# Will this change to a Trainium2 kernel pass its check?

The kernel runs 4 model parts in a row (eva02, gmlpl, whispd, pythia410) on the 8 cores of one Trainium2 chip. It is written with Tile and Bass and kept as a source tree under src/, which a build step joins into one file. The check builds it, runs it in the instruction-level simulator with the race detector on, and compares the outputs with a reference. The source before the change passes.

## The change

~~~diff
--- a/src/common/warm.py
+++ b/src/common/warm.py
@@ -17,14 +17,16 @@
     def add(self, cost, work):
         self.left.append((cost, work))
     def idle(self, s, n):
-        while self.left and self.left[0][0] <= n:
-            cost, work = self.left.pop(0)
-            wait(self.env.nc.tensor, s.bank7)
-            s.bank7 = work(s)
-            s.keep(s.bank7, *self.env.arena.homes([BANK]))
-            n -= cost
-        warm(self.env, s, self.k, n)
+        fits = bool(self.left) and self.left[0][0] <= n
+        warm(self.env, s, self.k, n - self.left[0][0] if fits else n)
+        if fits:
+            self.piece(s)
+    def piece(self, s):
+        _, work = self.left.pop(0)
+        wait(self.env.nc.tensor, s.bank7)
+        s.bank7 = work(s)
+        s.keep(s.bank7, *self.env.arena.homes([BANK]))
     def rest(self, s, n):
         for _ in range(min(n, len(self.left))):
-            self.idle(s, self.left[0][0])
+            self.piece(s)
 
--- a/src/eva02/front.py
+++ b/src/eva02/front.py
@@ -45,6 +45,8 @@
         s.keep(u, p.csx)
     def columns(self):
         nc, p, s = self.env.nc, self.p, self.s
+        self.done.append(s.dve(nc.vector.tensor_copy(p.ga[:], p.ga16[:])))
+        s.keep(self.done[-1], p.ga16)
         ct = p.cols.turn(self.env, self.k.ident, s)
         wait(nc.vector, ct)
         self.bq8 = s.dve(nc.vector.tensor_scalar(out=p.bq8[:], in0=p.cols("b_q"), scalar1=0.125, scalar2=None, op0=Alu.mult))
@@ -56,7 +58,7 @@
     nc, a = env.nc, env.arena
     turned = [None] * c.KT
     def block(kt, i):
-        tr = nc.tensor.transpose(a.bank16(kt, c.TOKENS)[:, i * 128:(i + 1) * 128], p.xn[i][:, kt * 128:(kt + 1) * 128], k.ident[:])
+        tr = nc.tensor.transpose(a.bank16(kt, c.TOKENS)[:, i * 128:(i + 1) * 128], p.xn[i][:, kt::c.KT], k.ident[:])
         if i == c.SLOTS - 1:
             turned[kt] = s.pe(tr)
     for i in range(c.SLOTS):
@@ -69,7 +71,7 @@
         block(c.KT - 1, i)
     ready = []
     for kt in range(c.KT):
-        ps, g, b = a.bank16(kt, c.TOKENS), p.cols("g_a", kt), p.cols("b_a", kt)
+        ps, g, b = a.bank16(kt, c.TOKENS), p.ga[:, 0, kt:kt + 1], p.ga[:, 1, kt:kt + 1]
         if kt in ON_ACT:
             wait(nc.scalar, turned[kt], banks_free)
             ready.append(s.act(nc.scalar.activation(out=p.ht[:, kt, :], in_=ps, func=Act.Identity, scale=g, bias=b)))
@@ -77,6 +79,7 @@
             wait(nc.vector, turned[kt])
             ready.append(s.dve(nc.vector.tensor_scalar(out=p.ht[:, kt, :], in0=ps, scalar1=g, scalar2=b, op0=Alu.mult, op1=Alu.add)))
     s.keep(turned[-1], *p.x, *p.xn)
+    s.keep(ready, p.ga)
     return ready
 def keys_queries(env, s, p, w, ready):
     nc, a = env.nc, env.arena
--- a/src/eva02/load.py
+++ b/src/eva02/load.py
@@ -4,10 +4,11 @@
     return ap.rearrange("(k p) n -> p k n", p=128)
 def first(env, p, stream):
     s, x = env.src, env.src("eva02_x")
-    w = {n: [(t, t[:], by_k(s("eva02_w_" + n)))] for t, n in ((p.wk, "k"), (p.wq, "q"), (p.wv, "v"))}
+    w = {n: [(t, t[:], s("eva02_w_" + n).rearrange("(p k) n -> p k n", p=128))] for t, n in ((p.wk, "k"), (p.wq, "q"), (p.wv, "v"))}
     tables = [(p.cs, p.cs[:, i], s("eva02_" + n).rearrange("(s p) e -> p s e", p=128)) for i, n in enumerate(("cos", "sin"))]
     stream.load(*[[(p.x[i], p.x[i][:], x[tile * 128:(tile + 1) * 128, :])] for i, tile in enumerate(c.ORDER)], w["v"])
-    stream.load(tables, p.cols.loads(), w["k"], w["q"], queue="act")
+    gains = [(p.ga16, p.ga16[:, i], s("eva02_" + n).rearrange("(p k) -> p k", p=128)) for i, n in enumerate(("g_a", "b_a"))]
+    stream.load(gains, tables, w["k"], w["q"], p.cols.loads(), queue="act")
 def second(env, p, stream):
     s, me = env.src, env.rank_on(env.nc.sync)
     stream.load([(p.wo, p.wo[:], s("eva02_w_o"))], p.cols2.loads())
--- a/src/eva02/plan.py
+++ b/src/eva02/plan.py
@@ -12,6 +12,8 @@
         self.wk, self.wq, self.wv = (t(f"e_w{n}", [128, c.KT, c.COLS]) for n in "kqv")
         self.cs = t("e_cs", [128, 2, c.SLOTS, 32])
         self.csx = t("e_csx", [128, 2, c.SLOTS, 128])
+        self.ga16 = t("e_ga16", [128, 2, c.KT])
+        self.ga = t("e_ga", [128, 2, c.KT], F32)
         self.raw = t("e_rawk", [128, c.TOKENS])
         self.ln1 = [NormBuffers(a["front"], f"e_ln1_{i}", 128, c.D, k.power) for i in range(c.SLOTS)]
         a["front"].rewind()
@@ -38,7 +40,7 @@
         self.pt = [t(f"e_pt{i}", [128, c.TOKENS]) for i in range(2)]
         self.wo = t("e_wo", [128, c.D])
         self.w = {w: Wave(env, a["wave_" + w], k, w) for w in c.WAVES}
-        self.cols = Columns(env, a["main"], "e", 2, [(n, s("eva02_" + n), 128) for n in ("g_a", "b_a", "b_q", "b_k", "b_v")])
+        self.cols = Columns(env, a["main"], "e", 2, [(n, s("eva02_" + n), 128) for n in ("b_q", "b_k", "b_v")])
 class Wave:
     def __init__(self, env, zone, k, w):
         t, n, own = zone.take, len(c.WAVES[w]), c.own_rows(w)
--- a/src/schedule.py
+++ b/src/schedule.py
@@ -89,7 +89,7 @@
     with meet(env, "a", w.xb[:]) as m:
         whisp.enter_rows(env, k, w, g.bout, 0)
         m.gather(w.y1[:], whisp.TO_ALL)
-    whisp.source_rest(env, 16)
+    whisp.pieces(env, 16)
     wload.output_weights(env, w, stream)
     with meet(env, "a", w.mg[:]) as m:
         whisp.self_attend(env, k, w)
@@ -136,7 +136,7 @@
         m.scatter(gb.part[:], a=16)
     pcache.tables(env, q)
     eva.columns(env, k, q.cols)
-    whisp.source_rest(env, 6)
+    whisp.pieces(env, 6)
     with meet(env, "a", q.land[:, 0, :]) as m:
         pythia.tokens(env, k, q, w.y)
         m.scatter(q.part[:], whisp.TO_OWNERS, a=pc.OWN)
--- a/src/whispd/steps.py
+++ b/src/whispd/steps.py
@@ -7,7 +7,7 @@
 from src.whispd.block import back, heads_t, norm_sum, turn
 TO_OWNERS = "R (S a) n -> S (R a) n"
 TO_ALL = "R a n -> S (R a) n"
-def source_rest(env, n):
+def pieces(env, n):
     with Section(env, "pieces") as s:
         env.fill.rest(s, n)
 def enter_rows(env, k, p, bias, pair, idle=0):
~~~

## Review

Nothing has been printed yet beyond the change itself, which touches warm.py, front.py, load.py, plan.py, schedule.py and steps.py. How does src/eva02/front.py order the uses of p.cols, the tensors it keeps and the blocks it transposes?

~~~text
$ cat -n src/eva02/front.py | sed -n '1,80p'
1	from concourse.mybir import AluOpType as Alu
2	from concourse.mybir import ActivationFunctionType as Act
3	from src.common.norm import row_apply, row_stats
4	from src.common.section import wait
5	from src.common.warm import warm
6	from src.eva02 import config as c
7	ON_ACT = (1, 3, 5)
8	HALF = c.TOKENS // 2
9	def norm(env, s, p, beside):
10	    nc, out = env.nc, []
11	    for i in range(c.SLOTS):
12	        buf = p.ln1[i]
13	        t = row_stats(env, s, buf, p.x[i][:], c.EPS)
14	        if i < c.SLOTS - 1:
15	            wait(nc.vector, buf.aggregated)
16	            u = s.dve(nc.vector.tensor_scalar(out=buf.mv[:, 0:1], in0=buf.mv[:, 0:1], scalar1=-1.0, scalar2=None, op0=Alu.mult))
17	            wait(nc.gpsimd, t, u)
18	            t = s.pool(nc.gpsimd.tensor_tensor(out=buf.mv[:, 0:1], in0=buf.mv[:, 0:1], in1=buf.mv[:, 1:2], op=Alu.mult))
19	            wait(nc.scalar, t)
20	            out.append(s.act(nc.scalar.activation(out=p.xn[i][:], in_=p.x[i][:], func=Act.Identity, scale=buf.mv[:, 1:2], bias=buf.mv[:, 0:1])))
21	            s.keep(out[-1], buf.mv)
22	        else:
23	            out.append(row_apply(env, s, buf, p.xn[i][:], p.x[i][:], t))
24	        if i in beside:
25	            beside[i]()
26	    return out
27	class Tables:
28	    def __init__(self, env, s, p, k):
29	        self.env, self.s, self.p, self.k, self.done = env, s, p, k, []
30	    def expand(self):
31	        nc, p, s = self.env.nc, self.p, self.s
32	        for i in range(2):
33	            for two in range(2):
34	                dst = p.csx[:, i].rearrange("p s (h e two) -> p s h e two", h=c.HEADS, two=2)[:, :, :, :, two]
35	                src = p.cs[:, i].unsqueeze(2).to_broadcast([128, c.SLOTS, c.HEADS, 32])
36	                t = s.pool(nc.gpsimd.tensor_copy(dst, src))
37	            wait(nc.tensor, t)
38	            ps = self.env.arena.bank16(i, c.TOKENS)
39	            for slot in range(c.SLOTS):
40	                tr = nc.tensor.transpose(ps[:, slot * 128:(slot + 1) * 128], p.csx[:, i, c.ORDER[slot], :], self.k.ident[:])
41	            u = s.pe(tr)
42	            wait(nc.scalar, u)
43	            self.done.append(s.act(nc.scalar.copy((p.cos, p.sin)[i][:], ps)))
44	        s.keep(t, p.cs)
45	        s.keep(u, p.csx)
46	    def columns(self):
47	        nc, p, s = self.env.nc, self.p, self.s
48	        ct = p.cols.turn(self.env, self.k.ident, s)
49	        wait(nc.vector, ct)
50	        self.bq8 = s.dve(nc.vector.tensor_scalar(out=p.bq8[:], in0=p.cols("b_q"), scalar1=0.125, scalar2=None, op0=Alu.mult))
51	        pairs = p.rot[:].rearrange("p (e two) -> p e two", two=2)
52	        ident = self.k.ident[:].rearrange("p (e two) -> p e two", two=2)
53	        nc.vector.tensor_scalar_mul(pairs[:, :, 0], ident[:, :, 1], -1.0)
54	        self.done.append(s.dve(nc.vector.tensor_copy(pairs[:, :, 1], ident[:, :, 0])))
55	def turn(env, s, p, k, normed, banks_free):
56	    nc, a = env.nc, env.arena
57	    turned = [None] * c.KT
58	    def block(kt, i):
59	        tr = nc.tensor.transpose(a.bank16(kt, c.TOKENS)[:, i * 128:(i + 1) * 128], p.xn[i][:, kt * 128:(kt + 1) * 128], k.ident[:])
60	        if i == c.SLOTS - 1:
61	            turned[kt] = s.pe(tr)
62	    for i in range(c.SLOTS):
63	        wait(nc.tensor, normed[i], banks_free if i == 0 else None)
64	        for kt in range(c.KT - 1):
65	            block(kt, i)
66	        if i < c.SLOTS - 1:
67	            warm(env, s, k, 3)
68	    for i in range(c.SLOTS):
69	        block(c.KT - 1, i)
70	    ready = []
71	    for kt in range(c.KT):
72	        ps, g, b = a.bank16(kt, c.TOKENS), p.cols("g_a", kt), p.cols("b_a", kt)
73	        if kt in ON_ACT:
74	            wait(nc.scalar, turned[kt], banks_free)
75	            ready.append(s.act(nc.scalar.activation(out=p.ht[:, kt, :], in_=ps, func=Act.Identity, scale=g, bias=b)))
76	        else:
77	            wait(nc.vector, turned[kt])
78	            ready.append(s.dve(nc.vector.tensor_scalar(out=p.ht[:, kt, :], in0=ps, scalar1=g, scalar2=b, op0=Alu.mult, op1=Alu.add)))
79	    s.keep(turned[-1], *p.x, *p.xn)
80	    return ready
~~~

front.py imports wait from src/common/section.py and calls on a section for its keeps. What do keep, dve, act and the end of a section do about waits and releases?

~~~text
$ cat -n src/common/section.py | sed -n '1,59p'
1	from collections import namedtuple
2	Tick = namedtuple("Tick", "line n")
3	class Line:
4	    def __init__(self, tc, name, step=1):
5	        self.sem, self.step, self.n = tc.alloc_semaphore(name), step, 0
6	    def mark(self, inst):
7	        inst.then_inc(self.sem, self.step)
8	        self.n += self.step
9	        return Tick(self, self.n)
10	    @property
11	    def now(self):
12	        return Tick(self, self.n)
13	def flat(ticks):
14	    for t in ticks:
15	        if isinstance(t, (list, tuple)) and not isinstance(t, Tick):
16	            yield from flat(t)
17	        elif t is not None:
18	            yield t
19	def wait(engine, *ticks):
20	    top = {}
21	    for t in flat(ticks):
22	        if t.n > top.get(t.line, 0):
23	            top[t.line] = t.n
24	    for line, n in top.items():
25	        engine.wait_ge(line.sem, n)
26	class Section:
27	    def __init__(self, env, name):
28	        self.env, self.name, self.done = env, name, {}
29	        self.lines, self.kept, self.bank7 = env.lines, {}, None
30	    def __enter__(self):
31	        for line in self.lines.values():
32	            line.n = 0
33	        self.guard = self.env.tc.tile_critical(name=self.name, done=self.done)
34	        self.guard.__enter__()
35	        return self
36	    def __exit__(self, *error):
37	        if error[0] is None:
38	            for (_, line), (tensor, n) in self.kept.items():
39	                self.done.setdefault((line.sem, n), []).append(tensor[:])
40	            for line in self.lines.values():
41	                if line.n:
42	                    self.done.setdefault((line.sem, line.n), [])
43	        return self.guard.__exit__(*error)
44	    def pe(self, inst):
45	        return self.lines["pe"].mark(inst)
46	    def act(self, inst):
47	        return self.lines["act"].mark(inst)
48	    def dve(self, inst):
49	        return self.lines["dve"].mark(inst)
50	    def pool(self, inst):
51	        return self.lines["pool"].mark(inst)
52	    def now(self, name):
53	        return self.lines[name].now
54	    def keep(self, ticks, *tensors):
55	        for tick in flat([ticks]):
56	            for tensor in tensors:
57	                key = tensor.name, tick.line
58	                if tick.n > self.kept.get(key, (None, 0))[1]:
59	                    self.kept[key] = tensor, tick.n
~~~

Section.keep stores one count per tensor and line, and __exit__ in section.py lines 37 to 43 hands the counts with tensor views to the critical section. Of the callers of the fill, the printed lines showed only the rest in the diff of whispd/steps.py. Where in src/schedule.py do eva02's front, the loads and the source pieces stand in the order of the program?

~~~text
$ cat -n src/schedule.py | sed -n '1,80p'
1	from concourse import mybir
2	from concourse.mybir import dt
3	from src.common.constants import Constants
4	from src.common.env import Env
5	from src.common.exchange import SPREAD, STATS, meet
6	from src.common.stream import Stream
7	from src.common.warm import Fill
8	from src.eva02 import config as ec
9	from src.eva02 import load as eload
10	from src.eva02 import steps as eva
11	from src.eva02.attention import Pipeline
12	from src.eva02.plan import Plan as EvaPlan
13	from src.gmlpl import config as gc
14	from src.gmlpl import load as gload
15	from src.gmlpl import steps as gmlp
16	from src.gmlpl.plan import Plan as GmlpPlan
17	from src.pythia410 import cache as pcache
18	from src.pythia410 import config as pc
19	from src.pythia410 import load as pload
20	from src.pythia410 import steps as pythia
21	from src.pythia410.plan import Plan as PythiaPlan
22	from src.whispd import config as wc
23	from src.whispd import enter as wenter
24	from src.whispd import load as wload
25	from src.whispd import steps as whisp
26	from src.whispd.source import Source
27	from src.whispd.plan import Plan as WhispPlan
28	ZONES = (("const", 1792), ("front", 43520), ("main", 22528), ("wave_a", 33920), ("wave_b", 44288), ("side", 58496), ("link", 8192))
29	ORDERED = {mybir.EngineType.PE, mybir.EngineType.Activation, mybir.EngineType.DVE, mybir.EngineType.Pool}
30	TO_DRAM = "R (b a) d -> S b (R a) d"
31	def program(env, k, stream, e, g, w, q):
32	    ea, eb, ga, gb = e.w["a"], e.w["b"], g.w["a"], g.w["b"]
33	    pa, pb = Pipeline(env, e, k, "a", 2), Pipeline(env, e, k, "b", 2)
34	    e.cols2.clear(env)
35	    w.cols.clear(env)
36	    eload.first(env, e, stream)
37	    wload.mask(env, w)
38	    eload.second(env, e, stream)
39	    wload.source(env, w, stream)
40	    eva.project(env, k, e)
41	    eload.third(env, e, stream)
42	    eva.columns(env, k, e.cols2, w.cols)
43	    Source(env, w, k, env.fill)
44	    with meet(env, "a", ea.land[:]) as m:
45	        eva.attend(env, pa)
46	        m.scatter(ea.part[:], a=16)
47	    k.select(env)
48	    with meet(env, "a", ea.rows[:]) as m:
49	        eva.attend(env, pb, 4)
50	        eva.own_rows(env, k, e, "a", pb)
51	        m.gather(ea.xn[:], SPREAD, a=16)
52	    with meet(env, "b", eb.land[:]) as m:
53	        eva.attend(env, pb)
54	        m.scatter(eb.part[:], a=16)
55	    with meet(env, "a", ea.st_all[:]) as m:
56	        eva.gate(env, k, e, "a")
57	        m.gather(ea.st_rows[:], STATS)
58	    gload.weights(env, g, stream, after=ea.ht)
59	    with meet(env, "b", eb.rows[:]) as m:
60	        eva.own_rows(env, k, e, "b", 2)
61	        m.gather(eb.xn[:], SPREAD, a=16)
62	    with meet(env, "a", ea.land[:]) as m:
63	        eva.down(env, k, e, "a", idle=4)
64	        m.scatter(ea.part[:], a=16)
65	    wload.attention_weights(env, w, stream, after=ea.mv)
66	    eva.gate(env, k, e, "b", [0])
67	    with meet(env, "a", ga.rows[:], env.y0[0:2]) as m:
68	        eva.finish(env, k, e, "a", 2)
69	        gmlp.norm_rows(env, g, "a", ea.out)
70	        m.gather(ga.xn[:], SPREAD, a=16)
71	        m.gather(ea.out[:], TO_DRAM, a=16)
72	    eva.gate(env, k, e, "b", [1])
73	    gmlp.ahead(env, k, g)
74	    with meet(env, "a", ga.st_all[:]) as m:
75	        gmlp.project_in(env, k, g, "a", main=False)
76	        m.gather(ga.st_rows[:], STATS)
77	    wload.ffn_weights(env, w, stream, after=ga.ht)
78	    wenter.residual_rows(env, w)
79	    eva.store(env, ea)
80	    gmlp.project_main(env, k, g, "a")
~~~

The first part of schedule.py runs eload.first, eva.project, then eva.columns, and gives Source the env.fill. The hazards so far are the order of ga16, ga and the reads in turn, the bank7 use in the pieces, and the transposed layout. What does src/eva02/steps.py pass as banks_free, and in what order does it run columns, turn and values?

~~~text
$ cat -n src/eva02/steps.py | sed -n '1,80p'
1	from src.common import shared_stats
2	from src.common.rows import turn_slots
3	from src.common.section import Section, wait
4	from src.common.warm import warm
5	from src.eva02 import config as c
6	from src.eva02 import ffn, front, own
7	def project(env, k, p):
8	    pairs, a = env.arena.pairs, env.arena
9	    w, wb = p.w["a"], p.w["b"]
10	    with Section(env, "eva_front") as s:
11	        tabs = front.Tables(env, s, p, k)
12	        warm(env, s, k, 10)
13	        normed = front.norm(env, s, p, {1: tabs.expand, 2: tabs.columns})
14	        ready = front.turn(env, s, p, k, normed, tabs.done)
15	        raw, qraw = front.keys_queries(env, s, p, w, ready)
16	        kr = front.Rotation(env, s, p, p.raw[:], p.kk[:], slice(0, c.TOKENS), a.pair(2, front.HALF), p.turnsin[0][:])
17	        qa = front.Rotation(env, s, p, w.raw[:], w.q[:], slice(0, 256), a.bank(3, 256), p.turnsin[1][:, :256])
18	        qb = front.Rotation(env, s, p, wb.raw[:], wb.q[:], slice(256, 640), a.bank(1, 384), p.turnsin[0][:, :384])
19	        qa.swap(qraw, ready)
20	        kr.swap(raw, ready)
21	        qbraw = front.queries(env, s, p, wb, 0, raw, None)
22	        kr.cosine(raw, on_pool=True)
23	        qa.cosine(qraw)
24	        qa.sine()
25	        kr.sine()
26	        qa.add()
27	        kr.add()
28	        vdone = front.values(env, s, p, None, ready)
29	        qb.swap(qbraw)
30	        qb.cosine(qbraw)
31	        qb.sine(kr.done)
32	        qb.add()
33	        s.keep(kr.done, p.raw, p.kk)
34	        s.keep(qa.done, w.raw, w.q)
35	        s.keep(qb.done, wb.raw, wb.q)
36	        s.keep(s.now("pe"), p.ht, p.wk, p.wq, p.wv, p.rot, k.ident)
37	        s.keep(vdone, p.v, pairs[3], pairs[4])
38	        s.keep([qb.read, qbraw], pairs[0])
39	        s.keep([qa.read, qraw], pairs[1])
40	        s.keep(kr.read, pairs[2])
41	        s.keep(qb.done, *p.turnsin, p.cos, p.sin, p.cols.cols)
42	        s.keep(vdone, p.cols.cols, p.bq8)
43	def columns(env, k, *sets):
44	    with Section(env, "columns") as s:
45	        free = None
46	        for cols in sets:
47	            wait(env.nc.tensor, free)
48	            free = cols.turn(env, k.ident, s)
49	            s.keep(free, cols.cols, env.arena.pairs[3])
50	def attend(env, pipe, rounds=None):
51	    with Section(env, "eva_attend") as s:
52	        pipe.use(s)
53	        pipe.run(rounds) if rounds else pipe.finish()
54	def own_rows(env, k, p, wave, pair, idle=0):
55	    with Section(env, f"eva_own_{wave}") as s:
56	        env.fill.idle(s, idle)
57	        own.after_attention(env, s, p, k, p.w[wave], pair if isinstance(pair, int) else pair.take()[0])
58	def gate(env, k, p, wave, slots=None, idle=0):
59	    w, pairs = p.w[wave], env.arena.pairs
60	    slots = range(w.n) if slots is None else slots
61	    with Section(env, f"eva_gate_{wave}") as s:
62	        env.fill.idle(s, idle)
63	        ready = None
64	        if 0 in slots:
65	            ready = turn_slots(env, s, k, w.rows, w.ht, (4, 5, 6), p.cols2, "g_m", "b_m", (1, 3, 5))
66	            s.keep(ready[-3:], pairs[2], pairs[3])
67	            s.keep(ready, p.cols2.cols)
68	        used = {}
69	        for i in slots:
70	            used[i] = ffn.gate_slot(env, s, p, k, w, i, i % 2, ready if i == slots[0] else None, used.get(i - 2, [None])[0])
71	        if w.n - 1 in slots:
72	            t = shared_stats.turn_out(env, s, k, w.hst, w.st_rows, 6, used[w.n - 1][1], ready)
73	            s.keep(t, pairs[3])
74	def down(env, k, p, wave, slots=None, idle=0):
75	    w, pairs = p.w[wave], env.arena.pairs
76	    slots = range(w.n) if slots is None else slots
77	    with Section(env, f"eva_down_{wave}") as s:
78	        env.fill.idle(s, idle)
79	        ready = None
80	        if 0 in slots:
~~~

Of the rest of schedule.py, from line 81 on, only the context of the diff has been printed; the change renames source_rest at two places in them. Where do the pieces stand against the meets and tables there, and which other uses of env.fill does the rest of the program hold?

~~~text
$ cat -n src/schedule.py | sed -n '81,160p'
81	    with meet(env, "b", eb.st_all[:]) as m:
82	        eva.gate(env, k, e, "b", [2])
83	        m.gather(eb.st_rows[:], STATS)
84	    with meet(env, "a", w.land[:, 0, :], ga.land[:]) as m:
85	        gmlp.mix(env, k, g, "a")
86	        m.scatter(g.part3[:], whisp.TO_OWNERS, a=wc.OWN)
87	        gmlp.partials(env, k, g, "a")
88	        m.scatter(ga.part[:], a=16)
89	    with meet(env, "a", w.xb[:]) as m:
90	        whisp.enter_rows(env, k, w, g.bout, 0)
91	        m.gather(w.y1[:], whisp.TO_ALL)
92	    whisp.source_rest(env, 16)
93	    wload.output_weights(env, w, stream)
94	    with meet(env, "a", w.mg[:]) as m:
95	        whisp.self_attend(env, k, w)
96	        m.gather(w.mix[:], STATS)
97	    pload.attention_weights(env, q, stream, after=w.mixt)
98	    with meet(env, "b", eb.land[:]) as m:
99	        eva.down(env, k, e, "b", [0])
100	        eva.down(env, k, e, "b", [1, 2])
101	        m.scatter(eb.part[:], a=16)
102	    with meet(env, "a", w.pays[:], env.y1[0:2]) as m:
103	        whisp.cross_attend(env, k, w)
104	        m.scatter(w.pay[:], "R (S a) n -> S a R n", a=wc.OWN)
105	        gmlp.finish(env, k, g, "a", ea.out, 1)
106	        m.gather(ga.out[:], TO_DRAM, a=16)
107	    gmlp.store(env, ga)
108	    pload.keys(env, q, stream, pcache.CHUNKS, after=w.fm)
109	    with meet(env, "a", w.xn[:]) as m:
110	        whisp.join(env, k, w)
111	        m.gather(w.xn2[:], whisp.TO_ALL)
112	    pcache.clear(env, q)
113	    with meet(env, "b", gb.rows[:], env.y0[2:5]) as m:
114	        eva.finish(env, k, e, "b", 1)
115	        gmlp.norm_rows(env, g, "b", eb.out)
116	        m.gather(gb.xn[:], SPREAD, a=16)
117	        m.gather(eb.out[:], TO_DRAM, a=16)
118	    pload.values(env, q, stream, after=w.cmixt)
119	    pload.rows(env, q, stream)
120	    pload.ffn_weights(env, q, stream)
121	    pcache.pieces(env, q, k, env.fill, pcache.CHUNKS)
122	    with meet(env, "a", w.land[:, 0, :]) as m:
123	        whisp.feed_forward(env, k, w)
124	        m.scatter(w.pd[:], whisp.TO_OWNERS, a=wc.OWN)
125	    eva.store(env, eb)
126	    with meet(env, "b", gb.st_all[:]) as m:
127	        gmlp.project_in(env, k, g, "b", main=False)
128	        m.gather(gb.st_rows[:], STATS)
129	    with meet(env, "a", w.y[:]) as m:
130	        whisp.finish(env, k, w)
131	        m.gather(w.y2own[:], whisp.TO_ALL)
132	    gmlp.project_main(env, k, g, "b")
133	    with meet(env, "b", gb.land[:]) as m:
134	        gmlp.mix(env, k, g, "b")
135	        gmlp.partials(env, k, g, "b")
136	        m.scatter(gb.part[:], a=16)
137	    pcache.tables(env, q)
138	    eva.columns(env, k, q.cols)
139	    whisp.source_rest(env, 6)
140	    with meet(env, "a", q.land[:, 0, :]) as m:
141	        pythia.tokens(env, k, q, w.y)
142	        m.scatter(q.part[:], whisp.TO_OWNERS, a=pc.OWN)
143	    with meet(env, "b", env.y1[2:4]) as m:
144	        gmlp.finish(env, k, g, "b", eb.out, 1)
145	        m.gather(gb.out[:], TO_DRAM, a=16)
146	    whisp.store(env, w)
147	    with meet(env, "a", q.y[:]) as m:
148	        pythia.finish(env, k, q)
149	        m.gather(q.yown[:], whisp.TO_ALL)
150	    gmlp.store(env, gb)
151	    pythia.store(env, q)
152	def run(tc, ins, outs):
153	    env = Env(tc, ins, outs, ZONES)
154	    nc = env.nc
155	    env.y0 = nc.dram_tensor("y0_all", [ec.SLOTS, 128, ec.D], dt.bfloat16)
156	    env.y1 = nc.dram_tensor("y1_all", [gc.TILES, 128, gc.D], dt.bfloat16)
157	    with tc.manual_schedule(engines=ORDERED):
158	        k = Constants(env, env.arena["const"])
159	        stream, env.fill = Stream(env), Fill(env, k)
160	        e, g = EvaPlan(env, k), GmlpPlan(env, k)
~~~

Section.bank7 starts as None in section.py line 29, and nothing printed has shown the old Fill in full. What do warm and Fill in src/common/warm.py write, wait for and keep around bank 7?

~~~text
$ cat -n src/common/warm.py | sed -n '1,29p'
1	from src.common.section import wait
2	BANK = 7
3	def warm(env, s, k, n):
4	    if n <= 0:
5	        return None
6	    from_ident = k.ident[:].unsqueeze(1).to_broadcast([128, 4, 128])
7	    wait(env.nc.tensor, s.bank7)
8	    s.bank7 = None
9	    for _ in range(n):
10	        mm = env.nc.tensor.matmul(env.arena.bank(BANK), lhsT=k.ident[:], rhs=from_ident, start=True, stop=True)
11	    t = s.pe(mm)
12	    s.keep(t, k.ident, *env.arena.homes([BANK]))
13	    return t
14	class Fill:
15	    def __init__(self, env, k):
16	        self.env, self.k, self.left = env, k, []
17	    def add(self, cost, work):
18	        self.left.append((cost, work))
19	    def idle(self, s, n):
20	        while self.left and self.left[0][0] <= n:
21	            cost, work = self.left.pop(0)
22	            wait(self.env.nc.tensor, s.bank7)
23	            s.bank7 = work(s)
24	            s.keep(s.bank7, *self.env.arena.homes([BANK]))
25	            n -= cost
26	        warm(self.env, s, self.k, n)
27	    def rest(self, s, n):
28	        for _ in range(min(n, len(self.left))):
29	            self.idle(s, self.left[0][0])
~~~

warm.py line 7 makes the tensor engine wait for s.bank7, and the new idle leaves the tick of the piece behind without a warm after it. schedule.py line 43 calls Source with env.fill, but its lines did not show the work of a piece. Which banks, tiles, waits and ticks does a piece of src/whispd/source.py use, and which costs does it add?

~~~text
$ cat -n src/whispd/source.py | sed -n '1,53p'
1	from concourse.mybir import ActivationFunctionType as Act
2	from src.common.section import wait
3	from src.common.warm import BANK
4	from src.whispd import config as c
5	class Source:
6	    def __init__(self, env, p, k, fill):
7	        self.env, self.nc, self.p, self.k = env, env.nc, p, k
8	        self.section, self.turned = None, None
9	        for kt in range(c.KT):
10	            fill.add(4, lambda s, kt=kt: self.turn(s, kt))
11	        for g in range(len(c.GROUPS)):
12	            for h in range(2):
13	                fill.add(5, lambda s, g=g, h=h: self.keys(s, g, h))
14	        for i in range(c.ST):
15	            fill.add(3, lambda s, i=i: self.values(s, i))
16	    def turn(self, s, kt):
17	        nc, p = self.nc, self.p
18	        ps = self.env.arena.bank16(BANK, c.SRC)
19	        for i in range(c.ST):
20	            tr = nc.tensor.transpose(ps[:, i * 128:(i + 1) * 128], p.mem[:, i, kt * 128:(kt + 1) * 128], self.k.ident[:])
21	        t = s.pe(tr)
22	        wait(nc.scalar, t)
23	        self.section, self.turned = s, s.act(nc.scalar.copy(p.memt[:, kt, :], ps))
24	        s.keep(t, p.mem, self.k.ident)
25	        s.keep(self.turned, p.memt)
26	        return self.turned
27	    def ready(self, s):
28	        wait(self.nc.tensor, self.turned if self.section is s else None)
29	    def keys(self, s, g, h):
30	        nc, p, (x, m) = self.nc, self.p, c.GROUPS[g]
31	        ps, cols = self.env.arena.bank(BANK, 384, m), slice(h * 384, (h + 1) * 384)
32	        self.ready(s)
33	        for kt in range(c.KT):
34	            mm = nc.tensor.matmul(ps, lhsT=p.wckv[:, kt, 0, x:x + m], rhs=p.memt[:, kt, cols], start=kt == 0, stop=kt == c.KT - 1)
35	        t = s.pe(mm)
36	        wait(nc.scalar, t)
37	        u = s.act(nc.scalar.activation(out=p.ckt[g][:, cols], in_=ps, func=Act.Identity, bias=p.cols(f"b_ck{g}")))
38	        s.keep(t, p.wckv, p.memt)
39	        s.keep(u, p.ckt[g], p.cols.cols)
40	        return u
41	    def values(self, s, i):
42	        nc, p = self.nc, self.p
43	        ps = self.env.arena.bank(BANK, c.COLS)
44	        self.ready(s)
45	        nc.tensor.matmul(ps, lhsT=self.k.ones[:], rhs=p.bv[:, 1, :], start=True, stop=False)
46	        for kt in range(c.KT):
47	            mm = nc.tensor.matmul(ps, lhsT=p.memt[:, kt, i * 128:(i + 1) * 128], rhs=p.wckv[:, kt, 1, :], start=False, stop=kt == c.KT - 1)
48	        t = s.pe(mm)
49	        wait(nc.scalar, t)
50	        u = s.act(nc.scalar.copy(p.cv[:, i, :], ps))
51	        s.keep(t, p.memt, p.wckv, self.k.ones, p.bv)
52	        s.keep(u, p.cv)
53	        return u
~~~

source.py adds pieces of cost 4, 5 and 3, and the new Fill.idle does one piece after the warming where the old one did as many as fit before it. Which idle callers and arguments does src/ hold?

~~~text
$ grep -rnE 'fill\.|idle=|\.left' src
src/gmlpl/steps.py:16:        env.fill.idle(s, 12)
src/gmlpl/steps.py:17:def project_in(env, k, p, wave, idle=0, main=True):
src/gmlpl/steps.py:20:        env.fill.idle(s, idle)
src/gmlpl/steps.py:33:def mix(env, k, p, wave, idle=0):
src/gmlpl/steps.py:36:        env.fill.idle(s, idle)
src/gmlpl/steps.py:39:        env.fill.idle(s, 9)
src/schedule.py:63:        eva.down(env, k, e, "a", idle=4)
src/common/warm.py:16:        self.env, self.k, self.left = env, k, []
src/common/warm.py:18:        self.left.append((cost, work))
src/common/warm.py:20:        while self.left and self.left[0][0] <= n:
src/common/warm.py:21:            cost, work = self.left.pop(0)
src/common/warm.py:28:        for _ in range(min(n, len(self.left))):
src/common/warm.py:29:            self.idle(s, self.left[0][0])
src/common/exchange.py:8:        self.cc, self.left = cc, list(zip(dsts, cc.sems))
src/common/exchange.py:10:        dst, sem = self.left.pop(0)
src/whispd/source.py:10:            fill.add(4, lambda s, kt=kt: self.turn(s, kt))
src/whispd/source.py:13:                fill.add(5, lambda s, g=g, h=h: self.keys(s, g, h))
src/whispd/source.py:15:            fill.add(3, lambda s, i=i: self.values(s, i))
src/whispd/steps.py:12:        env.fill.rest(s, n)
src/whispd/steps.py:13:def enter_rows(env, k, p, bias, pair, idle=0):
src/whispd/steps.py:15:        env.fill.idle(s, idle)
src/whispd/steps.py:17:def self_attend(env, k, p, idle=0):
src/whispd/steps.py:19:        env.fill.idle(s, idle)
src/whispd/steps.py:20:        env.fill.idle(s, 14)
src/whispd/steps.py:27:def cross_attend(env, k, p, idle=0):
src/whispd/steps.py:30:        env.fill.idle(s, idle)
src/whispd/steps.py:36:        env.fill.idle(s, 14)
src/whispd/steps.py:42:def join(env, k, p, idle=0):
src/whispd/steps.py:45:        env.fill.idle(s, idle)
src/whispd/steps.py:47:        env.fill.idle(s, 14)
src/whispd/steps.py:54:        env.fill.idle(s, 14)
src/whispd/steps.py:57:def feed_forward(env, k, p, idle=0):
src/whispd/steps.py:59:        env.fill.idle(s, idle)
src/whispd/steps.py:66:def finish(env, k, p, idle=0):
src/whispd/steps.py:69:        env.fill.idle(s, idle)
src/pythia410/steps.py:4:def tokens(env, k, p, y, idle=0):
src/pythia410/steps.py:6:        env.fill.idle(s, idle)
src/pythia410/steps.py:8:        env.fill.idle(s, 16)
src/pythia410/steps.py:17:def finish(env, k, p, idle=0):
src/pythia410/steps.py:19:        env.fill.idle(s, idle)
(52 lines in all)
~~~

source.py counts its pieces by c.KT, c.GROUPS and c.ST of whispd, which no line has printed. Which values do these and the other constants have in src/whispd/config.py?

~~~text
$ cat -n src/whispd/config.py | sed -n '1,25p'
1	ALL8 = ("core_a", "core_b", "hbm")
2	HEADS4 = ("core_b", "hbm")
3	D = 768
4	KT = D // 128
5	T = 96
6	HALF = 48
7	OWN = 12
8	HEADS = 3
9	HD = 64
10	COLS = HEADS * HD
11	GROUPS = ((0, 128), (128, 64))
12	SRC = 768
13	ST = SRC // 128
14	FF = 384
15	FK = FF // 128
16	PAY = COLS // 2 + 6
17	EPS = 1e-5
18	MASK = -1e30
19	ON_ACT = (4, 5)
20	SHARDS = {"whispd_w_up": (None, ALL8), "whispd_b_up": (ALL8,), "whispd_w_down": (ALL8, None), "whispd_mem": ("core_a", None)}
21	for _n in ("q", "k", "v", "cq", "ck", "cv"):
22	    SHARDS["whispd_w_" + _n] = (None, HEADS4)
23	    SHARDS["whispd_b_" + _n] = (HEADS4,)
24	def head_rows(h):
25	    return (0, 64 * h) if h < 2 else (1, 0)
~~~

The grep showed idle calls at gmlpl/steps.py lines 16, 20, 36 and 39, with 12 and 9 among the arguments. What does each of these sections in src/gmlpl/steps.py do on the tensor engine after its idle?

~~~text
$ cat -n src/gmlpl/steps.py | sed -n '1,58p'
1	from src.common import shared_stats
2	from src.common.rows import turn_slots
3	from src.common.section import Section
4	from src.gmlpl import config as c
5	from src.gmlpl import enter, output, project, spatial
6	def ahead(env, k, p):
7	    pairs = env.arena.pairs
8	    with Section(env, "gmlp_ahead") as s:
9	        t = p.cols.turn(env, k.ident, s)
10	        s.keep(t, pairs[3], p.cols.cols)
11	        done = spatial.turn_positions(env, s, p, k, (4, 5))
12	        s.keep(done[-2:], pairs[2])
13	def norm_rows(env, p, wave, x):
14	    with Section(env, f"gmlp_enter_{wave}") as s:
15	        s.keep(enter.norm_own(env, s, p.w[wave], x[:c.OWN, :c.D]), x)
16	        env.fill.idle(s, 12)
17	def project_in(env, k, p, wave, idle=0, main=True):
18	    w, pairs = p.w[wave], env.arena.pairs
19	    with Section(env, f"gmlp_in_{wave}") as s:
20	        env.fill.idle(s, idle)
21	        ready = turn_slots(env, s, k, w.rows, w.ht, (4, 5, 6), p.cols, "g_a", "b_a", (1, 3, 5))
22	        s.keep(ready, p.cols.cols)
23	        s.keep(ready[-3:], pairs[2], pairs[3])
24	        st, used = project.gate_half(env, s, p, k, w, ready)
25	        s.keep(used, pairs[0])
26	        t = shared_stats.turn_out(env, s, k, w.vst, w.st_rows, 6, st, ready)
27	        s.keep(t, pairs[3])
28	        if main:
29	            s.keep(project.main_half(env, s, p, w, (2, 3, 4), ready), pairs[1], pairs[2])
30	def project_main(env, k, p, wave):
31	    with Section(env, f"gmlp_main_{wave}") as s:
32	        s.keep(project.main_half(env, s, p, p.w[wave], (2, 3, 4)), *env.arena.pairs[1:3])
33	def mix(env, k, p, wave, idle=0):
34	    w, pairs = p.w[wave], env.arena.pairs
35	    with Section(env, f"gmlp_mix_{wave}") as s:
36	        env.fill.idle(s, idle)
37	        ps_done, mv = shared_stats.collect(env, s, k, w.st_all, w.mv, w.n, 6, c.EPS)
38	        s.keep(ps_done, pairs[3])
39	        env.fill.idle(s, 9)
40	        normed = spatial.norm_gate(env, s, p, w, mv)
41	        mixed = spatial.mix(env, s, p, k, w, (4, 5, 6), normed, ps_done)
42	        s.keep(mixed, pairs[2], pairs[3], w.u)
43	        if wave == "a":
44	            t = output.partial(env, s, p, w, slice(1, 192, 2), 96, 0, p.part3, mixed)
45	            s.keep(t, p.part3)
46	def partials(env, k, p, wave):
47	    w = p.w[wave]
48	    with Section(env, f"gmlp_partials_{wave}") as s:
49	        for i in range(w.n):
50	            t = output.partial(env, s, p, w, slice(i * 128, (i + 1) * 128), 128, 1 - i, w.part[:, i, :], [None] * c.CK)
51	            s.keep(t, w.part)
52	def finish(env, k, p, wave, x, pair):
53	    with Section(env, f"gmlp_out_{wave}") as s:
54	        output.own_rows(env, s, p, k, p.w[wave], x[:c.OWN, :c.D], pair)
55	        s.keep(s.now("pe"), x)
56	def store(env, w):
57	    rows = slice(w.tokens.start, w.tokens.stop)
58	    env.nc.sync.dma_start(out=env.outs[1][rows, :].rearrange("(i p) d -> i p d", p=128), in_=env.y1[w.tiles[0]:w.tiles[-1] + 1])
~~~

The source adds 6 + 4 + 6 = 16 pieces by config.py lines 4, 11 and 13, and rest(16) at schedule.py line 92 can take all that are left. The second rest takes up to 6, after pcache.pieces at line 121. How many pieces, with which costs and waits, does src/pythia410/cache.py add?

~~~text
$ cat -n src/pythia410/cache.py | sed -n '1,26p'
1	from concourse.mybir import AluOpType as Alu
2	from src.common.section import wait
3	from src.common.warm import BANK
4	from src.pythia410 import config as c
5	CHUNKS = range(c.B // c.CHUNK)
6	def pieces(env, p, k, fill, chunks):
7	    for i in chunks:
8	        fill.add(5, lambda s, i=i: turn_keys(env, s, p, k, i))
9	def turn_keys(env, s, p, k, i):
10	    nc, kc = env.nc, p.kc[i]
11	    ps = env.arena.bank16(BANK, c.CHUNK * 128).rearrange("p (b s) -> p b s", b=c.CHUNK)
12	    for b in range(c.CHUNK):
13	        tr = nc.tensor.transpose(ps[:, b, :], kc[:, b, :], k.ident[:])
14	    t = s.pe(tr)
15	    wait(nc.scalar, t)
16	    u = s.act(nc.scalar.copy(p.kt[:, i * c.CHUNK:(i + 1) * c.CHUNK, 0:c.PAST], ps))
17	    s.keep(t, kc, k.ident)
18	    s.keep(u, p.kt)
19	    return u
20	def clear(env, p):
21	    env.nc.vector.memset(p.qd[:], 0.0)
22	def tables(env, p):
23	    nc, n = env.nc, c.ROT
24	    both = [c.B, 2, 2, n]
25	    nc.gpsimd.tensor_scalar(out=p.tab[:, :, 0:2, :], in0=p.cs[:].unsqueeze(2).to_broadcast(both), scalar1=0.125, scalar2=None, op0=Alu.mult)
26	    nc.gpsimd.tensor_copy(p.tab[:, :, 2:4, :], p.cs[:].unsqueeze(2).to_broadcast(both))
~~~

cache.py adds one piece of cost 5 per chunk; after that call, mix of wave b has an idle(9), the rest can take up to 6, and tokens has an idle(16). What are B, CHUNK and the other constants in src/pythia410/config.py?

~~~text
$ grep -rnE . src/pythia410/config.py
1:ALL8 = ("core_a", "core_b", "hbm")
2:D = 1024
3:KT = D // 128
4:B = 48
5:OWN = 6
6:HD = 64
7:COLS = 128
8:PAST = 128
9:KEYS = PAST + 1
10:FF = 512
11:FK = FF // 128
12:ROT = 8
13:EPS = 1e-5
14:CHUNK = 8
15:SHARDS = {
16:    "pythia410_w_q": (None, ALL8), "pythia410_w_k": (None, ALL8), "pythia410_w_v": (None, ALL8),
17:    "pythia410_b_q": (ALL8,), "pythia410_b_k": (ALL8,), "pythia410_b_v": (ALL8,),
18:    "pythia410_k_past": (None, ALL8, None, None), "pythia410_v_past": (None, ALL8, None, None),
19:    "pythia410_w_o": (ALL8, None), "pythia410_w_up": (None, ALL8), "pythia410_b_up": (ALL8,), "pythia410_w_down": (ALL8, None),
20:}
~~~

B / CHUNK = 48 / 8 = 6 pieces by config.py lines 4 and 14, one taken by mix of wave b and 5 by rest(6), so tokens finds no piece left. Does the changed kernel pass the check?

## Verdict

1. Layout: turn takes columns kt::KT of xn, and wk, wq, wv, ga16 use "(p k)". All place feature p*KT+kt on partition p of block kt, so the products agree.
2. ga: the DVE copy enters tabs.done. PE (front.py line 63) and ACT (line 74) wait for it; DVE reads wait for turned[kt], behind PE's wait. ga and ga16 are kept.
3. Fill now does at most one piece per idle, after the warm. Source has 16 pieces: down, norm_rows and mix take 3, leaving 13 for rest(16) before output_weights. The cache has 48 / 8 = 6: mix b takes one, rest(6) five, so tokens has none pending and the past keys in kt are complete.
4. The weightiest risk is the lost wait on bank7 after a piece. None of the bank numbers passed in gmlpl/steps.py is 7, and keep guards the home of bank 7 for later sections. ffn.py's down banks were not read.
5. Open: a strided transpose input was not looked up.

Forecast: passes.

## The check

~~~text
tile_stack_eva02_gmlpl_whispd_pythia410.py: 48 modules, 2337 lines
Relative error of output 0 in the simulator: 5.331e-03
Relative error of output 1 in the simulator: 6.437e-03
Relative error of output 2 in the simulator: 7.844e-03
Relative error of output 3 in the simulator: 8.276e-03
1 passed
~~~

## What the pass rests on

The check passed with relative errors from 5.331e-03 to 8.276e-03. By the counts read, the changed Fill leaves 13 source pieces for rest(16); w.wco shares the bytes of w.memt. Does output_weights in src/whispd/load.py load both w.wo and w.wco there, and with which groups?

~~~text
$ cat -n src/whispd/load.py | sed -n '1,24p'
1	from concourse.mybir import AluOpType as Alu
2	from src.whispd import config as c
3	def by_k(env, n):
4	    return env.src("whispd_w_" + n).rearrange("(k p) n -> p k n", p=128)
5	def source(env, p, stream):
6	    s = env.src
7	    stream.load(
8	        [(p.mem, p.mem[:], s("whispd_mem").rearrange("(i p) d -> p i d", p=128))],
9	        [(p.wckv, p.wckv[:, :, i, :], by_k(env, n)) for i, n in enumerate(("ck", "cv"))],
10	        p.cols.loads() + [(p.bv, p.bv[:, i, :], s("whispd_b_" + n).unsqueeze(0)) for i, n in enumerate(("v", "cv"))])
11	def attention_weights(env, p, stream, after=None):
12	    s = env.src
13	    stream.load(
14	        [(p.wqkv, p.wqkv[:, :, i, :], by_k(env, n)) for i, n in enumerate(("k", "q", "v"))],
15	        [(p.wcq, p.wcq[:], by_k(env, "cq"))],
16	        [(p.brow[i], p.brow[i][:], s("whispd_b_" + n).unsqueeze(0)) for i, n in enumerate(("o", "co", "down"))], after=after)
17	def ffn_weights(env, p, stream, after=None):
18	    stream.load([(p.wup, p.wup[:], by_k(env, "up"))], [(p.wdown, p.wdown[:], by_k(env, "down"))], after=after)
19	def output_weights(env, p, stream, after=None):
20	    stream.load([(p.wo, p.wo[:], by_k(env, "o"))], [(p.wco, p.wco[:], by_k(env, "co"))], after=after)
21	def mask(env, p):
22	    nc = env.nc
23	    nc.gpsimd.memset(p.mask[:], 0.0)
24	    nc.gpsimd.affine_select(out=p.mask[:], in_=p.mask[:], pattern=[[-1, c.T]], compare_op=Alu.is_ge, fill=c.MASK, base=0, channel_multiplier=1)
~~~

The printed lines did not show schedule.py after the change as it now lies in src/. Which lines now call the pieces, and does whisp.pieces(env, 16) occur once there?

~~~text
$ grep -rnE 'pieces\(env' src
src/schedule.py:92:    whisp.pieces(env, 16)
src/schedule.py:121:    pcache.pieces(env, q, k, env.fill, pcache.CHUNKS)
src/schedule.py:139:    whisp.pieces(env, 6)
src/whispd/steps.py:10:def pieces(env, n):
src/pythia410/cache.py:6:def pieces(env, p, k, fill, chunks):
~~~

load.py lines 19 and 20 load w.wo and w.wco right after the first rest, and w.wco lies on the bytes of w.memt; whisp.pieces(env, 16) occurs once, at schedule.py line 92. Does a rest of 10, enough for what the old idle left over, fail with the changed idle?

The count at schedule.py line 92 lets the rest finish the source before wload.output_weights at line 93. The changed idle leaves 3 turns, 4 keys and 6 values, 13 pieces. With a count of 10 the last 3 values stay behind. self_attend then runs one of them at its idle(14), and that piece reads w.memt after w.wco has been loaded onto its bytes. The check on reads should refuse those bytes.

~~~diff
--- a/src/schedule.py
+++ b/src/schedule.py
@@ -89,7 +89,7 @@
     with meet(env, "a", w.xb[:]) as m:
         whisp.enter_rows(env, k, w, g.bout, 0)
         m.gather(w.y1[:], whisp.TO_ALL)
-    whisp.pieces(env, 16)
+    whisp.pieces(env, 10)
     wload.output_weights(env, w, stream)
     with meet(env, "a", w.mg[:]) as m:
         whisp.self_attend(env, k, w)
~~~

Likely a bad read: a matmul of a values piece in whispd/source.py line 47 should read w_memt, whose bytes were last written through w_wco, with a message of potentially conflicting bytes.

~~~text
tile_stack_eva02_gmlpl_whispd_pythia410.py: 48 modules, 2337 lines
Relative error of output 0 in the simulator: 5.331e-03
Relative error of output 1 in the simulator: 6.437e-03
Relative error of output 2 in the simulator: 7.844e-03
Relative error of output 3 in the simulator: 8.276e-03
1 passed
~~~

The check passed with a rest of 10, and its output did not show why; the count of 13 left pieces was made from a grep cut at 40 of 52 lines, with no src/eva02 line but in schedule.py. Which lines of src/eva02 call the fill, and with which arguments?

~~~text
$ grep -rnE 'fill\.|idle' src/eva02
src/eva02/steps.py:54:def own_rows(env, k, p, wave, pair, idle=0):
src/eva02/steps.py:56:        env.fill.idle(s, idle)
src/eva02/steps.py:58:def gate(env, k, p, wave, slots=None, idle=0):
src/eva02/steps.py:62:        env.fill.idle(s, idle)
src/eva02/steps.py:74:def down(env, k, p, wave, slots=None, idle=0):
src/eva02/steps.py:78:        env.fill.idle(s, idle)
src/eva02/steps.py:83:            env.fill.idle(s, 8)
src/eva02/steps.py:89:def finish(env, k, p, wave, pair, idle=0):
src/eva02/steps.py:91:        env.fill.idle(s, idle)
src/eva02/own.py:20:    env.fill.idle(s, 14)
src/eva02/own.py:32:    env.fill.idle(s, 7)
~~~

The rest of 10 sufficed, and of lines 81 to 96 of src/eva02/steps.py only those that the grep matched have been printed. What idles do down and finish hold there?

~~~text
$ cat -n src/eva02/steps.py | sed -n '74,96p'
74	def down(env, k, p, wave, slots=None, idle=0):
75	    w, pairs = p.w[wave], env.arena.pairs
76	    slots = range(w.n) if slots is None else slots
77	    with Section(env, f"eva_down_{wave}") as s:
78	        env.fill.idle(s, idle)
79	        ready = None
80	        if 0 in slots:
81	            ps_done, mv = shared_stats.collect(env, s, k, w.st_all, w.mv, w.n, 6, c.EPS)
82	            s.keep(ps_done, pairs[3])
83	            env.fill.idle(s, 8)
84	            ready = ffn.norm_hidden(env, s, p, k, w, mv, (4, 5, 6), ps_done)
85	            s.keep(s.now("act"), p.cols2.cols)
86	        used = {}
87	        for i in slots:
88	            used[i] = ffn.down_slot(env, s, p, w, i, i % 2, ready, used.get(i - 2))
89	def finish(env, k, p, wave, pair, idle=0):
90	    with Section(env, f"eva_out_{wave}") as s:
91	        env.fill.idle(s, idle)
92	        own.after_ffn(env, s, p, k, p.w[wave], pair)
93	def store(env, w):
94	    for i in w.slots:
95	        t = c.ORDER[i]
96	        env.nc.sync.dma_start(out=env.outs[0][t * 128:(t + 1) * 128, :], in_=env.y0[i])
~~~

down holds an idle(8) at steps.py line 83 and finish only passes on its argument at line 91, 0 by default; own.py has idles of 14 at line 20 and 7 at line 32, which the count of 13 had missed. Which of after_attention and after_ffn in src/eva02/own.py holds each of these idles?

~~~text
$ cat -n src/eva02/own.py | sed -n '1,33p'
1	from concourse.mybir import AluOpType as Alu
2	from src.common.norm import row_apply, row_stats
3	from src.common.own import sum_rows
4	from src.common.section import wait
5	from src.eva02 import config as c
6	def halves(t):
7	    return t.rearrange("p (h n) -> p h n", h=2)
8	def after_attention(env, s, p, k, w, pair, free=None):
9	    nc = env.nc
10	    ps = env.arena.pair(pair, 512, w.own)
11	    ticks = sum_rows(env, s, k, ps, w.land, w.own, w.n, 16, bias=p.brow[0][:], residual=w.xo, free=free)
12	    s.keep(ticks[-1], w.land, w.xo, p.brow[0], k.picks[16][0], k.ident, k.ones)
13	    t = row_stats(env, s, w.ln, [(ps[:, h, :], ticks[h]) for h in range(2)], c.EPS)
14	    for h in range(2):
15	        wait(nc.scalar, w.ln.read[h])
16	        copied = s.act(nc.scalar.copy(w.x1[:, h * 512:(h + 1) * 512], ps[:, h, :]))
17	    done = row_apply(env, s, w.ln, w.xn[:], w.x1[:], [t, copied])
18	    s.keep(copied, env.arena.pairs[pair])
19	    s.keep(done, w.xn, w.x1)
20	    env.fill.idle(s, 14)
21	    return done, copied
22	def after_ffn(env, s, p, k, w, pair, free=None):
23	    nc = env.nc
24	    ps = env.arena.pair(pair, 512, w.own)
25	    ticks = sum_rows(env, s, k, ps, w.land, w.own, w.n, 16, bias=p.brow[1][:], free=free)
26	    s.keep(ticks[-1], w.land, p.brow[1], k.picks[16][0], k.ones)
27	    out = []
28	    for h in range(2):
29	        wait(nc.vector, ticks[h])
30	        out.append(s.dve(nc.vector.tensor_tensor(out=halves(w.out[:])[:, h, :], in0=ps[:, h, :], in1=halves(w.x1[:])[:, h, :], op=Alu.add)))
31	    s.keep(out[-1], w.x1, w.out, env.arena.pairs[pair])
32	    env.fill.idle(s, 7)
33	    return out
~~~

own.py puts the idle(14) in after_attention and the idle(7) in after_ffn. Up to schedule.py line 92 one piece each goes to own_rows a, own_rows b, down (4), down (8), finish, norm_rows and mix, 7 in all, leaving 16 - 7 = 9, so 10 sufficed and the earlier 13 was wrong. Does a rest of 8, one short, fail?

The count at schedule.py line 92 guards the end of the source before wload.output_weights loads w.wco over the bytes of w.memt. The changed idle does 7 of the 16 pieces before it, so 9 are left. A rest of 8 leaves the last values piece to self_attend, whose idle(14) at whispd/steps.py line 20 covers its cost of 3. That piece reads w.memt after the load of w.wco. The check on reads should stop it.

~~~diff
--- a/src/schedule.py
+++ b/src/schedule.py
@@ -89,7 +89,7 @@
     with meet(env, "a", w.xb[:]) as m:
         whisp.enter_rows(env, k, w, g.bout, 0)
         m.gather(w.y1[:], whisp.TO_ALL)
-    whisp.pieces(env, 16)
+    whisp.pieces(env, 8)
     wload.output_weights(env, w, stream)
     with meet(env, "a", w.mg[:]) as m:
         whisp.self_attend(env, k, w)
~~~

Likely a bad read: the matmul at whispd/source.py line 47 reads w_memt, last written through w_wco, and the run should stop with a message of potentially conflicting bytes.

~~~text
tile_stack_eva02_gmlpl_whispd_pythia410.py: 48 modules, 2337 lines
E   concourse.bass_interp.WorkerFailure: Worker process crashed during simulation: 1 (exit code 1), 2 (exit code 1), 3 (exit code 1), 4 (exit code 1), 5 (exit code 1), 6 (exit code 1), 7 (exit code 1), 8 (exit code 1)
E   Worker 1 raised RuntimeError: Attempt to read data for sbuf tensor timed_kernel/w_memt_273 (id: 173) accessed memory that's potentially conflicting with
E     - timed_kernel/w_wco_275 (debug: Some(OpDebugInfo(OpDebugInfoData { op_name: None, tensorizer_id: None, filename: Some("tile_stack_eva02_gmlpl_whispd_pythia410.py"), lineno: Some(102), bass_funcname: Some("common_arena__Zone.take"), kernel_name: Some("test_tile_stack_eva02_gmlpl_whispd_pythia410:timed_kernel"), 
E    [len(self.mem_ids) = 255]
E   caused by RuntimeError: in instruction I-2235: OpDebugInfo(OpDebugInfoData { op_name: None, tensorizer_id: None, filename: Some("tile_stack_eva02_gmlpl_whispd_pythia410.py"), lineno: Some(764), bass_funcname: Some("whispd_source__Source.values"), kernel_name: Some("test_tile_stack_eva02_gmlpl_whispd_pythia410:timed_kernel"), 
E   (The other workers' errors are in this exception's `raised`, and on stderr.)
1 failed
~~~

## Why

Fill.idle in warm.py now does at most one piece per call. By the code, 7 of the 16 source pieces run before schedule.py line 92, and rest(16) takes the other 9 ahead of output_weights, which loads w.wco. A rest of 10 passed; a rest of 8 failed in Source.values, reading w_memt where w_wco conflicts. These two tries vary that count alone and do not isolate the feature layout, p.ga or the order around bank 7.

The forecast was right, but the first try rested on the 13 pieces of step 3, which missed the idles at own.py lines 20 and 32 and the idle(8) in down; 9 are left.

In these runs the kernel held when the rest finished every source piece before the load of w.wco, and failed when, by that count, it fell one piece short.

Read before the verdict: src/eva02/front.py:1-80, src/common/section.py:1-59, src/schedule.py:1-80, src/eva02/steps.py:1-80, src/schedule.py:81-160, src/common/warm.py:1-29, src/whispd/source.py:1-53, src/whispd/config.py:1-25, src/gmlpl/steps.py:1-58, src/pythia410/cache.py:1-26.
